# Will this change to a Trainium2 kernel pass its check?

The kernel runs 3 model parts in a row (gte, moonl, ernie) on the 8 cores of one Trainium2 chip. It is written with Tile and Bass and kept as a source tree under src/, which a build step joins into one file. The check builds it, runs it in the instruction-level simulator with the race detector on, and compares the outputs with a reference. The source before the change passes.

## The change

~~~diff
--- a/src/ernie/mlp.py
+++ b/src/ernie/mlp.py
@@ -14,6 +14,8 @@
             for t in range(8):
                 last = pe.matmul(out[:, f], w[:, t, f * 128 : f * 128 + 128], e.h2A[:, t, :], start=t == 0, stop=t == 7)
         last.then_inc(s.ep, 1)
+def pe_down(k):
+    pe, e, s = k.nc.tensor, k.e, k.s
     pe.wait_ge(s.eh, 2)
     y = k.bank.f32(7, 192).rearrange("p (t n) -> p t n", t=8)
     for m in range(8):
@@ -24,6 +26,8 @@
     act, e, s = k.nc.scalar, k.e, k.s
     act.wait_ge(s.ep, GATE)
     act.activation(e.eact[:], k.bank.f32(4, 72), ACT.Silu).then_inc(s.eh, 1)
+def act_part(k):
+    act, e, s = k.nc.scalar, k.e, k.s
     act.wait_ge(s.ep, DOWN)
     act.copy(e.epart[:], k.bank.f32(7, 192)).then_inc(s.ed, 1)
 def dve(k):
--- a/src/moonl/first.py
+++ b/src/moonl/first.py
@@ -70,7 +70,7 @@
         k.fill(1)
     last.then_inc(s.fd, 1)
     keys.pe(k, keys.REST)
-    k.fill(20)
+    k.fill(26)
     side.pe_rows(k)
 def act(k):
     act, m, s = k.nc.scalar, k.m, k.s
--- a/src/schedule.py
+++ b/src/schedule.py
@@ -83,8 +83,8 @@
     m_first.pool(k)
     e_oproj.pool(k)
     m_mlp.pool(k, (0, 1, 2))
+    m_rows.pool(k)
     e_mlp.pool(k)
-    m_rows.pool(k)
     m_rows.pool_done(k)
     for sem, sends in ((s.s_mpart, 3), (s.s_f2, 4), (s.sent, 17)):
         nc.gpsimd.wait_ge(sem, sends * SENT)
@@ -120,6 +120,7 @@
     e_oproj.pe(k)
     e_mlp.pe(k)
     m_rows.pe(k)
+    e_mlp.pe_down(k)
     e_mlp.finish_pe(k)
 def act(k):
     consts.act_loads(k)
@@ -146,6 +147,7 @@
     m_mlp.act_parts(k, (0, 1, 2))
     e_mlp.act(k)
     m_rows.act(k)
+    e_mlp.act_part(k)
     e_mlp.finish_act(k)
 def dve(k):
     k.pid_dve = k.nc.vector.partition_id()
@@ -175,11 +177,11 @@
     e_oproj.dve_rows(k)
     m_mlp.dve_own(k)
     e_oproj.dve_all(k)
-    e_mlp.dve(k)
     m_mlp.dve_sum(k)
     m_mlp.dve_last(k)
+    e_mlp.dve(k)
+    m_rows.dve(k)
     e_mlp.dve_part(k)
-    m_rows.dve(k)
     m_rows.dve_land(k)
     e_mlp.finish_dve(k)
 def run(tc, ins, outs):
~~~

## Review

The diff reorders calls in src/schedule.py for the gpsimd, tensor, scalar and vector engines, and splits two functions of src/ernie/mlp.py. What is the order of calls on gpsimd and tensor in src/schedule.py around the hunks, beginning with the pool function near line 83?

~~~text
$ cat -n src/schedule.py | sed -n '58,137p'
58	def pool(k):
59	    nc, s = k.nc, k.s
60	    consts.pool(k)
61	    g_qkv.pool_fill(k)
62	    g_turn.pool(k)
63	    g_qkv.pool(k, k.g.wkh, k.g.wk, "wk")
64	    g_qkv.pool(k, k.g.wqh, k.g.wq, "wq")
65	    exchange.hello(k)
66	    consts.pool_loads(k)
67	    attention.pool(k, k.ga)
68	    g_attn.pool(k)
69	    g_oproj.pool(k)
70	    m_reorder.pool(k)
71	    m_first.pool_clear(k)
72	    g_mlp.pool(k)
73	    m_inp.pool(k)
74	    m_proj.pool(k)
75	    m_lift.pool(k)
76	    g_rows.pool(k)
77	    g_side.pool_parts(k)
78	    attention.pool(k, k.ma)
79	    e_mlp.clear(k)
80	    g_side.pool_sum(k)
81	    m_attn.pool(k)
82	    m_oproj.pool(k)
83	    m_first.pool(k)
84	    e_oproj.pool(k)
85	    m_mlp.pool(k, (0, 1, 2))
86	    e_mlp.pool(k)
87	    m_rows.pool(k)
88	    m_rows.pool_done(k)
89	    for sem, sends in ((s.s_mpart, 3), (s.s_f2, 4), (s.sent, 17)):
90	        nc.gpsimd.wait_ge(sem, sends * SENT)
91	def pe(k):
92	    k.pid_pe = k.nc.tensor.partition_id()
93	    k.nc.tensor.wait_ge(k.s.ones, 1)
94	    warm.keep(k, 6, 7)
95	    g_turn.pe(k, (0, 1, 2))
96	    g_turn.pe_biases(k)
97	    g_turn.pe_tables(k)
98	    g_qkv.pe(k, 0)
99	    g_turn.pe(k, (3, 4))
100	    g_qkv.pe(k, 1)
101	    g_qkv.pe(k, 2)
102	    g_qkv.pe_values(k)
103	    g_attn.pe(k, k.ga)
104	    g_turn.pe_own(k)
105	    params.pe(k)
106	    g_oproj.pe(k)
107	    g_mlp.pe(k)
108	    m_inp.pe(k)
109	    m_proj.pe(k)
110	    g_rows.pe(k)
111	    g_side.pe_down(k)
112	    e_keys.pe(k, e_keys.EARLY)
113	    m_lift.pe(k)
114	    m_attn.pe(k, k.ma)
115	    m_oproj.pe(k)
116	    k.fill.give(m_mlp.steps(k))
117	    m_first.pe(k)
118	    e_qkv.pe(k)
119	    e_attn.pe(k)
120	    e_oproj.pe(k)
121	    e_mlp.pe(k)
122	    m_rows.pe(k)
123	    e_mlp.finish_pe(k)
124	def act(k):
125	    consts.act_loads(k)
126	    k.nc.scalar.preload_act_table_set("natural_log_exp_and_others")
127	    g_turn.act(k)
128	    g_qkv.act(k)
129	    attention.act(k, k.ga)
130	    g_turn.act_own(k)
131	    g_oproj.act(k)
132	    g_mlp.act(k)
133	    m_inp.act(k)
134	    m_proj.act(k)
135	    g_side.act_parts(k)
136	    e_keys.act(k, e_keys.EARLY)
137	    m_lift.act(k)
~~~

On tensor, e_mlp.pe (121), m_rows.pe (122), e_mlp.finish_pe (123); on gpsimd e_mlp.pool (86) precedes m_rows.pool (87). From the diff's ernie hunks: what do the functions of src/ernie/mlp.py, including clear, pool, dve, dve_part and the finish functions, wait for, signal, read and write?

~~~text
$ cat -n src/ernie/mlp.py | sed -n '1,80p'
1	from src.common import exchange, warm
2	from src.common.exchange import FIRST_GOT
3	from src.common.isa import ACT, ALU
4	from src.common.stream import landed
5	from src.ernie.config import DOWN, FT, GATE, TOTAL, UP
6	def pe(k):
7	    pe, e, s = k.nc.tensor, k.e, k.s
8	    for name in ("ewg", "ewu", "ewd"):
9	        landed(k, pe, name)
10	    pe.wait_ge(s.er3, 2)
11	    for w, bank in ((e.ewg, 4), (e.ewu, 5)):
12	        out = k.bank.f32(bank, 72).rearrange("p (f n) -> p f n", f=FT)
13	        for f in range(FT):
14	            for t in range(8):
15	                last = pe.matmul(out[:, f], w[:, t, f * 128 : f * 128 + 128], e.h2A[:, t, :], start=t == 0, stop=t == 7)
16	        last.then_inc(s.ep, 1)
17	    pe.wait_ge(s.eh, 2)
18	    y = k.bank.f32(7, 192).rearrange("p (t n) -> p t n", t=8)
19	    for m in range(8):
20	        for f in range(FT):
21	            last = pe.matmul(y[:, m, :], e.ewd[:, f, m * 128 : m * 128 + 128], e.ehid[:, f, :], start=f == 0, stop=f == FT - 1)
22	    last.then_inc(s.ep, 1)
23	def act(k):
24	    act, e, s = k.nc.scalar, k.e, k.s
25	    act.wait_ge(s.ep, GATE)
26	    act.activation(e.eact[:], k.bank.f32(4, 72), ACT.Silu).then_inc(s.eh, 1)
27	    act.wait_ge(s.ep, DOWN)
28	    act.copy(e.epart[:], k.bank.f32(7, 192)).then_inc(s.ed, 1)
29	def dve(k):
30	    dve, e, s = k.nc.vector, k.e, k.s
31	    dve.wait_ge(s.ep, UP)
32	    dve.wait_ge(s.eh, 1)
33	    dve.tensor_tensor(e.ehid[:].rearrange("p f n -> p (f n)"), e.eact[:], k.bank.f32(5, 72), op=ALU.mult).then_inc(s.eh, 1)
34	def dve_part(k):
35	    dve, e, s = k.nc.vector, k.e, k.s
36	    dve.wait_ge(s.ed, 1)
37	    dve.tensor_copy(e.parts[:, 0, :], e.epart[:]).then_inc(s.ef, 1)
38	def clear(k):
39	    k.nc.gpsimd.wait_ge(k.s.ko, 2)
40	    k.nc.gpsimd.wait_ge(k.s.qo_d, 1)
41	    k.nc.gpsimd.wait_ge(k.s.qo_a, 1)
42	    k.nc.gpsimd.memset(k.e.x2A[:, 1:8, :], 0.0).then_inc(k.s.ones, 1)
43	    k.nc.gpsimd.memset(k.e.parts[:, 1:8, :], 0.0).then_inc(k.s.ones, 1)
44	    k.nc.gpsimd.wait_ge(k.s.ones, 7)
45	    k.nc.gpsimd.wait_ge(k.s.mz, 2)
46	def pool(k):
47	    e, s = k.e, k.s
48	    k.nc.gpsimd.wait_ge(s.ed, 1)
49	    exchange.to_first(k, [e.parts[:, r, :] for r in range(8)], e.epart[:], s.xf)
50	def finish_pe(k):
51	    pe, e, s = k.nc.tensor, k.e, k.s
52	    warm.keep(k, 6, 0)
53	    pe.wait_ge(s.ef, 2)
54	    pe.wait_ge(s.xf, FIRST_GOT)
55	    for r in range(8):
56	        last = pe.matmul(k.bank.f32(6, 192), k.c.id[:], e.parts[:, r, :], start=r == 0, stop=r == 7)
57	    last.then_inc(s.ep, 1)
58	    pe.wait_ge(s.ey, 1)
59	    for half in range(2):
60	        for t in range(4):
61	            last = pe.transpose(k.bank.bf(4 + half, 512, rows=(0, 24))[:, t * 128 : t * 128 + 128], e.yT[:, 4 * half + t, :], k.c.id[:])
62	        last.then_inc(s.rwp, 1)
63	def finish_dve(k):
64	    dve, e, s = k.nc.vector, k.e, k.s
65	    dve.wait_ge(s.x2A, FIRST_GOT)
66	    dve.wait_ge(s.ep, TOTAL)
67	    out = e.yT[:].rearrange("p t (i r) -> p t i r", i=3)
68	    dve.tensor_tensor(out, k.bank.f32(6, 192).rearrange("p (t i r) -> p t i r", t=8, r=8), e.x2A[:].rearrange("p r (t i) -> p t i r", t=8), op=ALU.add).then_inc(s.ey, 1)
69	    dve.wait_ge(s.rwp, 5)
70	    dve.tensor_copy(e.erows[:, 0:512], k.bank.bf(4, 512, rows=(0, 24))).then_inc(s.done2, 1)
71	def finish_act(k):
72	    act, e, s = k.nc.scalar, k.e, k.s
73	    act.wait_ge(s.rwp, 6)
74	    act.copy(e.erows[:, 512:1024], k.bank.bf(5, 512, rows=(0, 24))).then_inc(s.done2, 1)
~~~

In src/ernie/mlp.py banks 4 and 5 hold gate and up until act line 26 and dve line 33 read them, and bank 7 holds the down product; line 69 waits rwp 5. Hazards: m_rows.pe may overwrite banks 4 or 5 before those reads; rwp, ef and ep counts; gpsimd order. Where are rwp, ef and the other semaphores of these functions used?

~~~text
$ grep -rnE 'import.*rows|as m_rows|as m_mlp|as e_mlp|as m_first|as e_oproj|\.rwp|s\.ef\b|s\.ey\b|s\.ed\b|s\.eh\b|s\.ep\b|s\.xf\b|s\.fd\b' src
src/gte/side.py:88:    last.then_inc(s.rwp, 1)
src/gte/side.py:91:    dve.wait_ge(s.rwp, 2)
src/gte/rows.py:7:    last.then_inc(s.rwp, 1)
src/gte/rows.py:10:    dve.wait_ge(s.rwp, 1)
src/ernie/mlp.py:16:        last.then_inc(s.ep, 1)
src/ernie/mlp.py:17:    pe.wait_ge(s.eh, 2)
src/ernie/mlp.py:22:    last.then_inc(s.ep, 1)
src/ernie/mlp.py:25:    act.wait_ge(s.ep, GATE)
src/ernie/mlp.py:26:    act.activation(e.eact[:], k.bank.f32(4, 72), ACT.Silu).then_inc(s.eh, 1)
src/ernie/mlp.py:27:    act.wait_ge(s.ep, DOWN)
src/ernie/mlp.py:28:    act.copy(e.epart[:], k.bank.f32(7, 192)).then_inc(s.ed, 1)
src/ernie/mlp.py:31:    dve.wait_ge(s.ep, UP)
src/ernie/mlp.py:32:    dve.wait_ge(s.eh, 1)
src/ernie/mlp.py:33:    dve.tensor_tensor(e.ehid[:].rearrange("p f n -> p (f n)"), e.eact[:], k.bank.f32(5, 72), op=ALU.mult).then_inc(s.eh, 1)
src/ernie/mlp.py:36:    dve.wait_ge(s.ed, 1)
src/ernie/mlp.py:37:    dve.tensor_copy(e.parts[:, 0, :], e.epart[:]).then_inc(s.ef, 1)
src/ernie/mlp.py:48:    k.nc.gpsimd.wait_ge(s.ed, 1)
src/ernie/mlp.py:49:    exchange.to_first(k, [e.parts[:, r, :] for r in range(8)], e.epart[:], s.xf)
src/ernie/mlp.py:53:    pe.wait_ge(s.ef, 2)
src/ernie/mlp.py:54:    pe.wait_ge(s.xf, FIRST_GOT)
src/ernie/mlp.py:57:    last.then_inc(s.ep, 1)
src/ernie/mlp.py:58:    pe.wait_ge(s.ey, 1)
src/ernie/mlp.py:62:        last.then_inc(s.rwp, 1)
src/ernie/mlp.py:66:    dve.wait_ge(s.ep, TOTAL)
src/ernie/mlp.py:68:    dve.tensor_tensor(out, k.bank.f32(6, 192).rearrange("p (t i r) -> p t i r", t=8, r=8), e.x2A[:].rearrange("p r (t i) -> p t i r", t=8), op=ALU.add).then_inc(s.ey, 1)
src/ernie/mlp.py:69:    dve.wait_ge(s.rwp, 5)
src/ernie/mlp.py:73:    act.wait_ge(s.rwp, 6)
src/ernie/attn.py:20:        last.then_inc(s.ep, 1)
src/ernie/attn.py:23:    pe.transpose(k.bank.f32(4, 128, rows=(0, COLS)), e.m1[:], k.c.id_f[:]).then_inc(s.ep, 1)
src/ernie/attn.py:27:        pe.matmul(bank(k, part), k.c.ones[:COLS, :], spread(e.dg[:], 1, n), start=False, stop=True, skip_group_check=True).then_inc(s.ep, 1)
src/ernie/attn.py:28:    pe.matmul(new, k.c.ones[:COLS, :], e.dg[:], start=False, stop=True, skip_group_check=True).then_inc(s.ep, 1)
src/ernie/attn.py:33:    last.then_inc(s.ep, 1)
src/ernie/attn.py:39:    last.then_inc(s.ep, 1)
src/ernie/attn.py:44:        act.wait_ge(s.ep, LESS[part])
src/ernie/attn.py:46:    act.wait_ge(s.ep, NEW_LESS)
src/ernie/attn.py:51:        dve.wait_ge(s.ep, SCORES[part])
src/ernie/attn.py:57:    dve.wait_ge(s.ep, MAXIMA)
src/ernie/attn.py:66:    dve.wait_ge(s.ep, SUMS)
src/ernie/attn.py:70:    dve.wait_ge(s.ep, MIXED)
src/ernie/qkv.py:28:    last.then_inc(s.ep, 1)
(61 lines in all)
~~~

The printed 40 of 61 lines show ep, eh, ed and rwp in src/ernie and src/gte, rwp being counted across both; the file of m_rows was not shown. From the same names in the diff: which lines of src/moonl touch rwp, ef, ep, fd or banks?

~~~text
$ grep -rnE '\.rwp|s\.ef\b|s\.ed\b|s\.eh\b|s\.ep\b|s\.xf\b|s\.fd\b|^def |k\.bank\.|bank\(|keep\(|fill' src/moonl
src/moonl/proj.py:8:def pe(k):
src/moonl/proj.py:13:        ps = k.bank.f32(bank, cols.stop - cols.start, rows=(0, 64))
src/moonl/proj.py:19:    pr = k.bank.f32(3, 256).rearrange("p (j n) -> p j n", j=4)
src/moonl/proj.py:20:    pn = k.bank.f32(2, 512).rearrange("p (j n) -> p j n", j=8)
src/moonl/proj.py:32:    pe.transpose(k.bank.bf(5, 64, rows=(64, 96)), m.kr[:], k.c.id[:64, :64]).then_inc(s.ltt, 1)
src/moonl/proj.py:35:        last = pe.transpose(k.bank.bf(6, 128)[:, 64 * t : 64 * t + 64], m.lat[:, t * 128 : t * 128 + 128], k.c.id[:64, :64])
src/moonl/proj.py:40:def act(k):
src/moonl/proj.py:43:    act.activation(m.junk[:], k.bank.f32(1, 256, rows=(0, 64)), ACT.Square, accum_out=m.ss[:]).then_inc(s.la, 1)
src/moonl/proj.py:49:    act.copy(m.krT[64:96, :], k.bank.bf(5, 64, rows=(64, 96))).then_inc(s.lx, 1)
src/moonl/proj.py:51:    act.copy(m.qn[:].rearrange("p j n -> p (j n)"), k.bank.f32(2, 512)).then_inc(s.qx, 1)
src/moonl/proj.py:52:def dve(k):
src/moonl/proj.py:55:    pk = k.bank.f32(4, 32, rows=(0, 64))
src/moonl/proj.py:58:    dve.tensor_scalar(m.lat[:], k.bank.f32(1, 256, rows=(0, 64)), m.ss[:], None, op0=ALU.mult).then_inc(s.la, 1)
src/moonl/proj.py:60:    pl = k.bank.bf(6, 128).rearrange("p (t n) -> p t n", t=2)
src/moonl/proj.py:64:    halves = k.bank.f32(3, 256).rearrange("p (h x n) -> p h x n", h=2, x=2)
src/moonl/proj.py:67:def pool(k):
src/moonl/first.py:15:def normed(k):
src/moonl/first.py:17:def residual(k):
src/moonl/first.py:19:def down(k):
src/moonl/first.py:20:    return k.bank.f32(6, 8 * COLS).rearrange("p (m b n) -> p b m n", m=8, b=len(SLOT))
src/moonl/first.py:21:def columns(ap):
src/moonl/first.py:23:def own(k):
src/moonl/first.py:25:def dve_residual(k, out):
src/moonl/first.py:29:def act_norm(k):
src/moonl/first.py:32:    rms_act(k, 2, 1, own(k), columns(m.fsq[:]), m.frs[:], k.bank.f32(6, FIRST), 8, k.c.eps[:, 1:2])
src/moonl/first.py:33:def pe_squares(k):
src/moonl/first.py:34:    rms_pe(k, 2, 1, columns(k.m.fsq[:]), k.bank.f32(6, FIRST), range(8))
src/moonl/first.py:35:def dve_norm(k):
src/moonl/first.py:42:def pool_send(k):
src/moonl/first.py:46:def pool_clear(k):
src/moonl/first.py:50:def pe(k):
src/moonl/first.py:59:        out = k.bank.f32(b, len(HIDDEN) * COLS).rearrange("p (f b n) -> p f b n", f=len(HIDDEN), b=len(SLOT))
src/moonl/first.py:66:    out = k.bank.f32(6, 8 * COLS).rearrange("p (m c) -> p m c", m=8)
src/moonl/first.py:70:        k.fill(1)
src/moonl/first.py:71:    last.then_inc(s.fd, 1)
src/moonl/first.py:73:    k.fill(20)
src/moonl/first.py:75:def act(k):
src/moonl/first.py:81:    act.activation(m.fact[:], k.bank.f32(4, len(HIDDEN) * COLS), CFG.FUNC).then_inc(s.fa, 1)
src/moonl/first.py:85:def dve(k):
src/moonl/first.py:89:    dve.tensor_tensor(m.fhid[:].rearrange("p f c -> p (f c)"), m.fact[:], k.bank.f32(5, len(HIDDEN) * COLS), op=ALU.mult).then_inc(s.fa, 1)
(105 lines in all)
~~~

The printed lines of src/moonl show no rwp up to first.py; the list stopped at 40 of 105. The diff changes k.fill(20) at src/moonl/first.py:73, followed by side.pe_rows. Which banks does this function use, and what stands after the fill?

~~~text
$ cat -n src/moonl/first.py | sed -n '1,80p'
1	from src.common import exchange
2	from src.common.consts import col
3	from src.common.exchange import GOT
4	from src.common.isa import ALU, BF, F32, cast, spread
5	from src.common.norms import TABLES, rms_act, rms_pe
6	from src.common.stream import landed
7	from src.ernie import keys
8	from src.gte import side
9	from src.moonl.config import CFG, FIRST, HIDDEN
10	from src.moonl.inp import x
11	SLOT = (1, 0, 2, 3)
12	OWN = SLOT.index(0)
13	N = 8 * FIRST
14	COLS = len(SLOT) * FIRST
15	def normed(k):
16	    return k.m.hF[:, :, 0 : N // 2].bitcast(BF).rearrange("p b (t n) -> p b t n", t=8)
17	def residual(k):
18	    return k.m.hF[:, :, N // 2 : N // 2 + N]
19	def down(k):
20	    return k.bank.f32(6, 8 * COLS).rearrange("p (m b n) -> p b m n", m=8, b=len(SLOT))
21	def columns(ap):
22	    return ap.rearrange("p (t n) -> p t n", t=8)
23	def own(k):
24	    return columns(residual(k)[:, OWN])
25	def dve_residual(k, out):
26	    dve = k.nc.vector
27	    for a, b in ((0, 6), (6, 8)):
28	        dve.tensor_tensor(own(k)[:, a:b], out[:, a:b, 0:FIRST], x(k, a, b - 1)[:, :, 0:FIRST], op=ALU.add).then_inc(k.s.fx, 1)
29	def act_norm(k):
30	    act, m, s = k.nc.scalar, k.m, k.s
31	    act.wait_ge(s.fx, 2)
32	    rms_act(k, 2, 1, own(k), columns(m.fsq[:]), m.frs[:], k.bank.f32(6, FIRST), 8, k.c.eps[:, 1:2])
33	def pe_squares(k):
34	    rms_pe(k, 2, 1, columns(k.m.fsq[:]), k.bank.f32(6, FIRST), range(8))
35	def dve_norm(k):
36	    dve, m, s = k.nc.vector, k.m, k.s
37	    dve.wait_ge(s.fx, 2)
38	    dve.tensor_tensor(columns(m.fxg[:]), own(k), cast(col(k, "moonl_g_m"), FIRST), op=ALU.mult).then_inc(s.ng, 1)
39	    dve.wait_ge(s.ng, 4)
40	    dve.wait_ge(s.nr, 4)
41	    dve.tensor_tensor(normed(k)[:, OWN], columns(m.fxg[:]), spread(m.frs[:], 1, 8), op=ALU.mult).then_inc(s.fh, 1)
42	def pool_send(k):
43	    m, s = k.m, k.s
44	    k.nc.gpsimd.wait_ge(s.fh, 1)
45	    exchange.to_die(k, [(x, m.hF[:, SLOT.index(x)], m.hF[:, OWN], s.xf1) for x in range(1, 4)], s.sent)
46	def pool_clear(k):
47	    k.nc.gpsimd.wait_ge(k.s.op, 1)
48	    k.nc.gpsimd.memset(k.m.mwd[:, 5], 0.0).then_inc(k.s.mz, 1)
49	    k.nc.gpsimd.memset(k.m.land1[:].bitcast(F32), 0.0).then_inc(k.s.mz, 1)
50	def pe(k):
51	    pe, m, s = k.nc.tensor, k.m, k.s
52	    for name in ("mwg", "mwu", "mwd"):
53	        landed(k, pe, name)
54	    pe.wait_ge(s.fh, 1)
55	    pe.wait_ge(s.xf1, 3 * GOT)
56	    for w, b in ((m.mwg, 4), (m.mwu, 5)):
57	        if b == 5:
58	            keys.copied(k, pe, keys.LAST[-1])
59	        out = k.bank.f32(b, len(HIDDEN) * COLS).rearrange("p (f b n) -> p f b n", f=len(HIDDEN), b=len(SLOT))
60	        for f, first in enumerate(HIDDEN):
61	            for t in range(8):
62	                last = pe.matmul(out[:, f], w[:, t, first : first + 128], normed(k)[:, :, t, :], start=t == 0, stop=t == 7)
63	        last.then_inc(s.fg, 1)
64	    side.pe_squares(k)
65	    pe.wait_ge(s.fa, 2)
66	    out = k.bank.f32(6, 8 * COLS).rearrange("p (m c) -> p m c", m=8)
67	    for f in range(len(HIDDEN)):
68	        for i in range(8):
69	            last = pe.matmul(out[:, i], m.mwd[:, f, i * 128 : i * 128 + 128], m.fhid[:, f, :], start=f == 0 and i == 0, stop=f == len(HIDDEN) - 1 and i == 7)
70	        k.fill(1)
71	    last.then_inc(s.fd, 1)
72	    keys.pe(k, keys.REST)
73	    k.fill(20)
74	    side.pe_rows(k)
75	def act(k):
76	    act, m, s = k.nc.scalar, k.m, k.s
77	    keys.act(k, keys.LAST)
78	    act.preload_act_table(CFG.FUNC)
79	    side.act_squares(k)
80	    act.wait_ge(s.fg, 1)
~~~

Banks 4, 5 and 6 are used by src/moonl/first.py lines 20, 81 and 89, as the grep of src/moonl showed. From the diff's k.fill and schedule.py:116: where is m_mlp.steps defined, and where does every rows module that schedule.py names come from?

~~~text
$ grep -rnE 'class Fill|def give|def steps|def __call__|m_rows|m_mlp|pe_rows|dve_land|pool_done|import .*(rows|mlp|side)|\.fill\b' src
src/gte/side.py:81:def pe_rows(k):
src/gte/mlp.py:1:from src.common import exchange, fill, mlp, norms, warm
src/gte/mlp.py:6:from src.gte import side
src/ernie/attn.py:17:            k.fill(1)
src/ernie/attn.py:21:    k.fill(6)
src/ernie/attn.py:24:    k.fill(4)
src/ernie/attn.py:29:    k.fill(5)
src/ernie/attn.py:36:        k.fill(1)
src/ernie/attn.py:40:    k.fill.to(96)
src/ernie/qkv.py:18:    k.fill(6)
src/ernie/qkv.py:27:            k.fill.beat(t, 5)
src/ernie/qkv.py:29:    k.fill(3)
src/ernie/qkv.py:32:    k.fill(2)
src/ernie/oproj.py:18:    k.fill(100)
src/ernie/oproj.py:23:    k.fill(24)
src/ernie/oproj.py:28:    k.fill.rest()
src/moonl/first.py:8:from src.gte import side
src/moonl/first.py:70:        k.fill(1)
src/moonl/first.py:73:    k.fill(20)
src/moonl/first.py:74:    side.pe_rows(k)
src/moonl/mlp.py:1:from src.common import exchange, mlp, norms
src/moonl/mlp.py:6:def steps(k):
src/moonl/rows.py:22:def dve_land(k):
src/moonl/rows.py:31:def pool_done(k):
src/moonl/oproj.py:8:from src.gte import side
src/schedule.py:8:from src.ernie import mlp as e_mlp
src/schedule.py:14:from src.gte import mlp as g_mlp
src/schedule.py:18:from src.gte import rows as g_rows
src/schedule.py:19:from src.gte import side as g_side
src/schedule.py:26:from src.moonl import mlp as m_mlp
src/schedule.py:31:from src.moonl import rows as m_rows
src/schedule.py:85:    m_mlp.pool(k, (0, 1, 2))
src/schedule.py:87:    m_rows.pool(k)
src/schedule.py:88:    m_rows.pool_done(k)
src/schedule.py:116:    k.fill.give(m_mlp.steps(k))
src/schedule.py:122:    m_rows.pe(k)
src/schedule.py:142:    m_mlp.act_up(k, (0,))
src/schedule.py:144:    m_mlp.act_up(k, (1, 2))
src/schedule.py:146:    m_mlp.act_parts(k, (0, 1, 2))
src/schedule.py:148:    m_rows.act(k)
(51 lines in all)
~~~

Fill is given m_mlp.steps (schedule.py:116); first.py:70 runs one step per HIDDEN entry and line 73 twenty, before side.pe_rows. Moving six steps forward could block the tensor engine or overwrite a bank. On scalar and vector, what stands before and after m_mlp.act_up, act_parts, dve_sum and dve_last?

~~~text
$ cat -n src/schedule.py | sed -n '124,187p'
124	def act(k):
125	    consts.act_loads(k)
126	    k.nc.scalar.preload_act_table_set("natural_log_exp_and_others")
127	    g_turn.act(k)
128	    g_qkv.act(k)
129	    attention.act(k, k.ga)
130	    g_turn.act_own(k)
131	    g_oproj.act(k)
132	    g_mlp.act(k)
133	    m_inp.act(k)
134	    m_proj.act(k)
135	    g_side.act_parts(k)
136	    e_keys.act(k, e_keys.EARLY)
137	    m_lift.act(k)
138	    attention.act(k, k.ma)
139	    m_oproj.act(k)
140	    m_first.act(k)
141	    e_qkv.act(k)
142	    m_mlp.act_up(k, (0,))
143	    e_attn.act(k)
144	    m_mlp.act_up(k, (1, 2))
145	    e_oproj.act(k)
146	    m_mlp.act_parts(k, (0, 1, 2))
147	    e_mlp.act(k)
148	    m_rows.act(k)
149	    e_mlp.finish_act(k)
150	def dve(k):
151	    k.pid_dve = k.nc.vector.partition_id()
152	    g_turn.dve(k)
153	    g_qkv.dve(k)
154	    attention.dve(k, k.ga)
155	    params.dve(k)
156	    g_oproj.dve(k)
157	    g_mlp.dve(k)
158	    m_inp.dve(k)
159	    g_side.dve_hidden(k)
160	    m_proj.dve(k)
161	    g_rows.dve(k)
162	    e_keys.dve(k, e_keys.EARLY)
163	    m_lift.dve(k)
164	    attention.dve(k, k.ma)
165	    m_oproj.dve(k)
166	    m_first.dve(k)
167	    e_qkv.dve(k)
168	    g_side.dve_rows(k)
169	    m_mlp.dve_up(k, (0,))
170	    e_qkv.dve_turn(k)
171	    e_attn.dve(k)
172	    e_attn.dve_mix(k)
173	    m_mlp.dve_up(k, (1, 2))
174	    e_oproj.dve(k)
175	    e_oproj.dve_rows(k)
176	    m_mlp.dve_own(k)
177	    e_oproj.dve_all(k)
178	    e_mlp.dve(k)
179	    m_mlp.dve_sum(k)
180	    m_mlp.dve_last(k)
181	    e_mlp.dve_part(k)
182	    m_rows.dve(k)
183	    m_rows.dve_land(k)
184	    e_mlp.finish_dve(k)
185	def run(tc, ins, outs):
186	    nc = tc.nc
187	    k = SimpleNamespace(tc=tc, nc=nc, ins=ins, outs=outs, s=sems.make(tc), bank=arena.Banks(nc), tables=consts.tables(nc), fill=fill.Fill())
~~~

The file list shows fill used in src/ernie/qkv.py, attn.py and oproj.py, and src/moonl/mlp.py importing src.common.mlp. Following k.fill and m_mlp.steps: where in src/common do the steps yield?

~~~text
$ grep -rnE 'yield|next\(|wait_ge.*(mlp|up|gate|down)|def (steps|up|down|act_up|give|rest|to|beat|pe|act|dve|__call__|__init__)|for .* in .*(steps|UNITS|parts|spans|hid)|bank\.(f32|bf)' src/common
src/common/params.py:2:def pe(k):
src/common/params.py:6:    pe.transpose(k.bank.bf(2, NROWS), c.par_rows[:], c.id[:NROWS, :NROWS]).then_inc(s.pcp, 1)
src/common/params.py:9:        last = pe.matmul(k.bank.f32(3, 1, at=j), c.ecs_rep[0:1, j].rearrange("p e x -> p (e x)"), c.ones[0:1, 0:1], start=True, stop=True)
src/common/params.py:11:def dve(k):
src/common/params.py:17:    dve.tensor_copy(c.par[:], k.bank.bf(2, NROWS)).then_inc(s.pcd, 1)
src/common/params.py:19:    dve.tensor_copy(c.ecs[:], k.bank.f32(3, 2)).then_inc(s.pcd, 1)
src/common/warm.py:4:        k.nc.tensor.matmul(k.bank.f32(bank, 512).rearrange("p (x n) -> p x n", x=4), k.c.ones[:], spread(k.c.ones[:], 1, 4), start=True, stop=True)
src/common/arena.py:23:    def __init__(self, nc):
src/common/mlp.py:5:    return k.bank.f32(b, n, at=j * n)
src/common/mlp.py:7:    return k.bank.f32(b, len(cfg.GROUPS[g]) * SLOTS * cfg.TOK)
src/common/mlp.py:9:    return k.bank.f32(cfg.DOWN + slot, cfg.KT * cfg.TOK)
src/common/mlp.py:10:def up_steps(k, cfg, xp, wg, wu, g, g0):
src/common/mlp.py:22:                yield
src/common/mlp.py:23:def up_act(k, cfg, buf, g, g0):
src/common/mlp.py:30:def up_dve(k, cfg, buf, hid, g, g0):
src/common/mlp.py:33:    dve.wait_ge(s.up, g0 + g + 1)
src/common/mlp.py:37:def down_steps(k, cfg, hid, wd, g0):
src/common/mlp.py:50:                    yield
src/common/consts.py:27:def act_loads(k):
src/common/fill.py:2:    for _ in steps:
src/common/fill.py:6:        next(steps)
src/common/fill.py:8:    def __init__(self):
src/common/fill.py:10:    def give(self, steps):
src/common/fill.py:12:    def __call__(self, n):
src/common/fill.py:14:            self.taken += next(self.steps, self) is not self
src/common/fill.py:15:    def beat(self, i, every):
src/common/fill.py:17:    def to(self, n):
src/common/fill.py:19:    def rest(self):
src/common/attention.py:2:def pe(k, a):
src/common/attention.py:41:def act(k, a):
src/common/attention.py:51:def dve(k, a):
src/common/exchange.py:7:def to_all(k, dst, src, arrived, sent, kind, pattern, **sizes):
src/common/exchange.py:12:def to_partner(k, dst, src, arrived, sent):
src/common/exchange.py:17:def to_die(k, moves, sent):
src/common/exchange.py:27:def to_first(k, slots, src, arrived):
src/common/norms.py:9:def act_rstd(k, total, count, eps, n, rs):
~~~

In schedule.py act_up(0) at 142 precedes e_attn.act, act_up(1,2) at 144 follows it, and dve_rows at 168 precedes dve_up(0). The grep pointed to up_steps and down_steps in src/common/mlp.py, lines 10 to 50. What do the steps wait for, in which banks do they write, and where does each yield fall?

~~~text
$ cat -n src/common/mlp.py | sed -n '1,60p'
1	from src.common.isa import ALU
2	SLOTS = 4
3	def bank(k, cfg, b, j):
4	    n = SLOTS * cfg.TOK
5	    return k.bank.f32(b, n, at=j * n)
6	def whole(k, cfg, b, g):
7	    return k.bank.f32(b, len(cfg.GROUPS[g]) * SLOTS * cfg.TOK)
8	def out(k, cfg, slot):
9	    return k.bank.f32(cfg.DOWN + slot, cfg.KT * cfg.TOK)
10	def up_steps(k, cfg, xp, wg, wu, g, g0):
11	    pe, s = k.nc.tensor, k.s
12	    if g >= 2:
13	        pe.wait_ge(s.hd, g0 + g - 1)
14	    for w, b, sem in ((wg, g % 2, s.gt), (wu, 2 + g % 2, s.up)):
15	        for j, f in enumerate(cfg.GROUPS[g]):
16	            first = cfg.TILES[f]
17	            dst = bank(k, cfg, b, j).rearrange("p (s n) -> p s n", s=SLOTS)
18	            for t in range(cfg.KT):
19	                last = pe.matmul(dst, w[:, t, first : first + 128], xp[:, :, t, :], start=t == 0, stop=t == cfg.KT - 1)
20	                if t == cfg.KT - 1 and f == cfg.GROUPS[g][-1]:
21	                    last.then_inc(sem, 1)
22	                yield
23	def up_act(k, cfg, buf, g, g0):
24	    act, s = k.nc.scalar, k.s
25	    src = whole(k, cfg, g % 2, g)
26	    act.wait_ge(s.gt, g0 + g + 1)
27	    if g >= 2:
28	        act.wait_ge(s.hd, g0 + g - 1)
29	    act.activation(buf[:, g % 2, : src.shape[1]], src, cfg.FUNC).then_inc(s.ga, 1)
30	def up_dve(k, cfg, buf, hid, g, g0):
31	    dve, s = k.nc.vector, k.s
32	    src, tiles = whole(k, cfg, 2 + g % 2, g), cfg.GROUPS[g]
33	    dve.wait_ge(s.up, g0 + g + 1)
34	    dve.wait_ge(s.ga, g0 + g + 1)
35	    dst = hid[:, tiles[0] : tiles[-1] + 1, :].rearrange("p m n -> p (m n)")
36	    dve.tensor_tensor(dst, buf[:, g % 2, : src.shape[1]], src, op=ALU.mult).then_inc(s.hd, 1)
37	def down_steps(k, cfg, hid, wd, g0):
38	    pe, s = k.nc.tensor, k.s
39	    for slot in cfg.ORDER:
40	        ps = out(k, cfg, slot)
41	        for g, tiles in enumerate(cfg.GROUPS):
42	            if slot == cfg.ORDER[0]:
43	                pe.wait_ge(s.hd, g0 + (max(g + 1, len(cfg.GROUPS) - 1) if cfg.DOWN < 4 else g + 1))
44	            for f in tiles:
45	                for m in range(cfg.KT):
46	                    last = pe.matmul(ps[:, m * cfg.TOK : (m + 1) * cfg.TOK], wd[:, f, m * 128 : (m + 1) * 128], hid[:, f, slot * cfg.TOK : (slot + 1) * cfg.TOK],
47	                                     start=f == 0 and m == 0, stop=f == len(cfg.TILES) - 1 and m == cfg.KT - 1)
48	                    if f == len(cfg.TILES) - 1 and m == cfg.KT - 1:
49	                        last.then_inc(s.dn, 1)
50	                    yield
51	def part_act(k, cfg, part, j, d0):
52	    act, s = k.nc.scalar, k.s
53	    x = cfg.ORDER[j]
54	    act.wait_ge(s.dn, d0 + j + 1)
55	    act.copy(part[:, x - 1], out(k, cfg, x)).then_inc(s.pt, 1)
56	def own_dve(k, cfg, x, u, d0):
57	    k.nc.vector.wait_ge(k.s.dn, d0 + SLOTS)
58	    k.nc.vector.tensor_tensor(u, x, out(k, cfg, 0), op=ALU.add).then_inc(k.s.su, 1)
59	def sum_dve(k, cfg, x, recv, u, arrived, u0):
60	    dve, s = k.nc.vector, k.s
~~~

common/mlp.py lines 10 to 22: group g writes gate to bank g%2 and up to bank 2+g%2, waiting only from group 2 on (hd); so an early step may write banks 0 to 3 unguarded. The first.py:74 call follows the fill. Which bank does side.pe_rows write, what does it wait for, and when is it read?

~~~text
$ cat -n src/gte/side.py | sed -n '36,95p'
36	    out = k.bank.f32(0, 6 * COLS).rearrange("p (m c) -> p m c", m=6)
37	    for m in range(6):
38	        for f in range(6):
39	            last = pe.matmul(out[:, m], g.wd[:, f, m * 128 : m * 128 + 128], g.hidS[:, f, :], start=f == 0, stop=f == 5)
40	    last.then_inc(s.dn, 1)
41	def act_parts(k):
42	    act, g, s = k.nc.scalar, k.g, k.s
43	    act.wait_ge(s.dn, RUN)
44	    act.copy(g.partS[:].rearrange("p x (m n) -> p x m n", m=6), down(k)[:, 1:4])
45	    act.copy(g.ownS[:], down(k)[:, 0]).then_inc(s.pt, 1)
46	def pool_parts(k):
47	    g, s = k.g, k.s
48	    k.nc.gpsimd.wait_ge(s.pt, PART)
49	    exchange.to_die(k, [(x, g.psumS[:, x - 1], g.partS[:, x - 1], s.xps) for x in range(1, 4)], s.sent)
50	def received(k):
51	    return k.g.psumS[:].rearrange("p x (t n) -> p x t n", t=6)
52	def pool_sum(k):
53	    pool, g, s = k.nc.gpsimd, k.g, k.s
54	    pool.wait_ge(s.no, norms.X1F)
55	    pool.wait_ge(s.xps, 3 * GOT)
56	    for j, more in enumerate((g.ownS[:], received(k)[:, 0], received(k)[:, 1])):
57	        if j:
58	            pool.wait_ge(s.su, SUMS + j)
59	        pool.tensor_tensor(g.x1F[:], g.x1F[:], more, op=ALU.add).then_inc(s.su, 1)
60	def dve_total(k):
61	    k.nc.vector.wait_ge(k.s.su, SUMS + 3)
62	    norms.ln_dve_sum(k, k.g.x1F[:], received(k)[:, 2], k.g.zbS[:], k.g.zS[:])
63	def sums(k):
64	    return k.bank.f32(6, SIDE, at=256), k.bank.f32(1, SIDE, at=256)
65	def pe_mean(k):
66	    norms.ln_pe_mean(k, [(k.s.zb, 3, k.g.zbS[:])], sums(k)[0])
67	def dve_center(k):
68	    norms.ln_dve_center(k, 2, 3, k.g.zS[:], k.g.cS[:], sums(k)[0])
69	def act_squares(k):
70	    norms.ln_act_squares(k, 2, k.g.cS[:], k.g.sqS[:])
71	def pool_gain(k):
72	    norms.ln_pool(k, 2, 3, k.g.cS[:], k.g.xgS[:], col(k, "gte_g_m"))
73	def pe_squares(k):
74	    norms.ln_pe_squares(k, 2, 3, k.g.sqS[:], sums(k)[1])
75	def act_rstd(k):
76	    norms.ln_act_rstd(k, 2, 3, 768, k.g.rsS[:], sums(k)[1], k.c.eps[:, 0:1])
77	def dve_out(k):
78	    norms.ln_dve_out(k, 2, 3, k.g.cS[:], k.g.xgS[:], k.g.rsS[:], col(k, "gte_b_m"), ((k.g.y0S[:], slice(0, SIDE)),))
79	def turned(k):
80	    return k.bank.bf(3, 768, rows=(0, SIDE))
81	def pe_rows(k):
82	    pe, s = k.nc.tensor, k.s
83	    pe.wait_ge(s.kev_a, len(keys.ON_ACT))
84	    pe.wait_ge(s.kev_d, len(keys.ON_DVE))
85	    pe.wait_ge(s.no, norms.Y0S)
86	    for t in range(6):
87	        last = pe.transpose(turned(k)[:, t * 128 : t * 128 + 128], k.g.y0S[:, t, :], k.c.id[:])
88	    last.then_inc(s.rwp, 1)
89	def dve_rows(k):
90	    dve, g, s = k.nc.vector, k.g, k.s
91	    dve.wait_ge(s.rwp, 2)
92	    dve.tensor_copy(g.rows[64:80], turned(k)).then_inc(s.rw, 1)
93	    dve.wait_ge(s.rw, 2)
94	    dve.tensor_copy(g.land0[:, 0, :], g.rows[:]).then_inc(s.rw, 1)
95	def pool_rows(k):
~~~

side.pe_rows writes bank 3 (line 80) after waiting kev_a, kev_d and no; dve_rows reads it after rwp 2. common/mlp.py:14 puts group 1's up in bank 3 without a wait. What are the banks of keys LAST and REST?

~~~text
$ grep -rnE '\bGROUPS ?=|^HIDDEN ?=|\bevery\b|^(REST|LAST|EARLY|ON_ACT|ON_DVE|BANKS?|[A-Z, ]*HIDDEN)\b.*=|bank\.bf\(|bank\.f32\([A-Za-z]|s\.rwp, [34]\)|def turned' src
src/gte/side.py:10:    return k.bank.f32(bank, len(HIDDEN) * COLS)
src/gte/side.py:79:def turned(k):
src/gte/side.py:80:    return k.bank.bf(3, 768, rows=(0, SIDE))
src/gte/turn.py:15:    return k.bank.bf(6 + j, 640)
src/gte/turn.py:31:        last = pe.transpose(k.bank.bf(4, 2, at=2 * part), k.c.b_rows[:, 128 * part : 128 * part + 128], k.c.id[:2, :2])
src/gte/turn.py:45:        last = pe.transpose(k.bank.bf(1, 480)[:, 80 * t : 80 * t + 80], g.xo[:, t * 128 : t * 128 + 128], k.c.id[:80, :80])
src/gte/turn.py:67:    nc.vector.tensor_copy(c.qkb[:], k.bank.bf(4, 4)).then_inc(s.par, 1)
src/gte/turn.py:77:    k.nc.scalar.copy(k.g.xoT[:].rearrange("p t n -> p (t n)"), k.bank.bf(1, 480)).then_inc(k.s.own, 1)
src/gte/config.py:6:HIDDEN = [128 * f for f in range(6)]
src/gte/config.py:7:GROUPS = [(0, 1), (2, 3), (4, 5)]
src/gte/config.py:11:CFG = SimpleNamespace(KT=KT, TOK=MAIN, TILES=HIDDEN, GROUPS=GROUPS, FUNC=FUNC, DOWN=4, ORDER=(1, 2, 3, 0))
src/gte/rows.py:6:        last = pe.transpose(k.bank.bf(7, 768, rows=(0, 64))[:, t * 128 : t * 128 + 128], g.y0M[:, t, :], k.c.id[:])
src/gte/rows.py:11:    dve.tensor_copy(g.rows[0:64], k.bank.bf(7, 768, rows=(0, 64))).then_inc(s.rw, 1)
src/gte/qkv.py:4:BANKS = ((4, 5), (6, 7), (0, 1))
src/gte/qkv.py:7:    return k.bank.f32(BANKS[b][part], 320)
src/gte/qkv.py:10:    return k.bank.f32(bank, 192 * len(tiles)).rearrange("p (t n) -> p t n", n=192)
src/gte/oproj.py:9:    return k.bank.f32(bank, 80), k.bank.f32(bank, 80, at=80)
src/gte/oproj.py:36:def turned(k):
src/gte/oproj.py:37:    return k.bank.bf(2, 480).rearrange("p (t n) -> p t n", t=6)
src/ernie/mlp.py:12:        out = k.bank.f32(bank, 72).rearrange("p (f n) -> p f n", f=FT)
src/ernie/mlp.py:61:            last = pe.transpose(k.bank.bf(4 + half, 512, rows=(0, 24))[:, t * 128 : t * 128 + 128], e.yT[:, 4 * half + t, :], k.c.id[:])
src/ernie/mlp.py:70:    dve.tensor_copy(e.erows[:, 0:512], k.bank.bf(4, 512, rows=(0, 24))).then_inc(s.done2, 1)
src/ernie/mlp.py:74:    act.copy(e.erows[:, 512:1024], k.bank.bf(5, 512, rows=(0, 24))).then_inc(s.done2, 1)
src/ernie/attn.py:7:    return k.bank.f32(b, COLS * n).rearrange("p (t c) -> p t c", c=COLS)
src/ernie/oproj.py:26:        last = pe.transpose(k.bank.bf(4, 1024, rows=(0, 3))[:, t * 128 : t * 128 + 128], e.eh2[:, t, :], k.c.id[:])
src/ernie/oproj.py:31:        last = pe.transpose(k.bank.bf(6, 192)[:, 24 * t : 24 * t + 24], e.h2R[:, t * 128 : t * 128 + 128], k.c.id[:24, :24])
src/ernie/oproj.py:56:    dve.tensor_copy(e.hrow[:], k.bank.bf(4, 1024, rows=(0, 3))).then_inc(s.er3, 1)
src/ernie/oproj.py:60:    dve.tensor_copy(e.h2A[:].rearrange("p t n -> p (t n)"), k.bank.bf(6, 192)).then_inc(s.er3, 1)
src/ernie/keys.py:2:GROUPS = [list(range(g, min(g + 4, 66))) for g in range(0, 66, 4)]
src/ernie/keys.py:3:EARLY, LATE, LAST, REST = range(8), range(8, 12), range(12, 16), range(16, len(GROUPS))
src/ernie/keys.py:4:BANKS = {EARLY: (4, 5, 6, 7), LATE: (2, 3, 4, 7), LAST: (2, 3, 7, 5), REST: (4,)}
src/ernie/keys.py:5:ON_DVE = (0, 2, 4, 6, 9, 11, 13, 15)
src/ernie/keys.py:6:ON_ACT = tuple(g for g in range(len(GROUPS)) if g not in ON_DVE)
src/ernie/keys.py:13:    return k.bank.f32(where(g)[0], 128 * len(GROUPS[g]))
src/moonl/proj.py:13:        ps = k.bank.f32(bank, cols.stop - cols.start, rows=(0, 64))
src/moonl/proj.py:32:    pe.transpose(k.bank.bf(5, 64, rows=(64, 96)), m.kr[:], k.c.id[:64, :64]).then_inc(s.ltt, 1)
src/moonl/proj.py:35:        last = pe.transpose(k.bank.bf(6, 128)[:, 64 * t : 64 * t + 64], m.lat[:, t * 128 : t * 128 + 128], k.c.id[:64, :64])
src/moonl/proj.py:49:    act.copy(m.krT[64:96, :], k.bank.bf(5, 64, rows=(64, 96))).then_inc(s.lx, 1)
src/moonl/proj.py:60:    pl = k.bank.bf(6, 128).rearrange("p (t n) -> p t n", t=2)
src/moonl/first.py:59:        out = k.bank.f32(b, len(HIDDEN) * COLS).rearrange("p (f b n) -> p f b n", f=len(HIDDEN), b=len(SLOT))
(62 lines in all)
~~~

keys.py puts LAST in banks 2, 3, 7, 5 and REST in bank 4; moonl's GROUPS, beat's rule and m_rows' banks were beyond the printed lines and stay open. Fill calls in src/ernie/qkv.py follow side.pe_rows. How many steps do they add before a wait orders the vector engine's bank 3 read in dve_rows?

~~~text
$ cat -n src/ernie/qkv.py | sed -n '1,60p'
1	from src.common.consts import col
2	from src.common.isa import ACT, ALU, cast, spread
3	from src.common.norms import EH6, act_rstd
4	from src.common.stream import landed
5	from src.ernie.config import PROJ, SWAP
6	def act(k):
7	    act, e, s = k.nc.scalar, k.e, k.s
8	    act.wait_ge(s.y3, 1)
9	    act.activation(e.esq[:], e.x6[:], ACT.Square).then_inc(s.nq, 1)
10	    act.wait_ge(s.ns, 10)
11	    act_rstd(k, k.bank.f32(7, 6), 1024, k.c.eps[:, 1:2], 6, e.ers[:])
12	def pe(k):
13	    pe, e, s = k.nc.tensor, k.e, k.s
14	    pe.wait_ge(s.nq, 7)
15	    for t in range(8):
16	        last = pe.matmul(k.bank.f32(7, 6).rearrange("p (s n) -> p s n", s=2), k.c.ones[:], e.esq[:, :, t, :], start=t == 0, stop=t == 7)
17	    last.then_inc(s.ns, 1)
18	    k.fill(6)
19	    for name in ("ewk", "ewv", "ewq"):
20	        landed(k, pe, name)
21	    pe.wait_ge(s.no, EH6)
22	    ps = k.bank.f32(4, 60).rearrange("p (j s n) -> p j s n", j=10, s=2)
23	    for j in range(10):
24	        w, first = ((e.ewq, 128 * j), (e.ewk, 0), (e.ewv, 0))[max(0, j - 7)]
25	        for t in range(8):
26	            last = pe.matmul(ps[:, j], w[:, t, first : first + 128], e.eh6[:, :, t, :], start=t == 0, stop=t == 7)
27	            k.fill.beat(t, 5)
28	    last.then_inc(s.ep, 1)
29	    k.fill(3)
30	    pe.wait_ge(s.er, 1)
31	    pe.matmul(k.bank.f32(5, 54), k.c.swap_f[:], e.qk[:, 0:9].rearrange("p j n -> p (j n)"), start=True, stop=True).then_inc(s.ep, 1)
32	    k.fill(2)
33	def dve(k):
34	    dve, e, s = k.nc.vector, k.e, k.s
35	    dve.wait_ge(s.y3, 1)
36	    dve.tensor_tensor(e.exg[:], e.x6[:], spread(cast(col(k, "ernie_g_a"), 3), 1, 2), op=ALU.mult).then_inc(s.ng, 1)
37	    dve.wait_ge(s.ng, 7)
38	    dve.wait_ge(s.nr, 7)
39	    dve.tensor_tensor(e.eh6[:], e.exg[:], spread(e.ers[:].rearrange("p (s n) -> p s n", s=2), 2, 8), op=ALU.mult).then_inc(s.no, 1)
40	def dve_turn(k):
41	    dve, e, s = k.nc.vector, k.e, k.s
42	    dve.wait_ge(s.ep, PROJ)
43	    dve.tensor_copy(e.qk[:].rearrange("p j n -> p (j n)"), k.bank.f32(4, 60)).then_inc(s.er, 1)
44	    dve.wait_ge(s.er, 1)
45	    dve.tensor_scalar(e.et[:], e.qk[:, 0:9], k.c.ecs[:, 0:1], None, op0=ALU.mult).then_inc(s.er, 1)
46	    dve.wait_ge(s.er, 2)
47	    dve.wait_ge(s.ep, SWAP)
48	    dve.scalar_tensor_tensor(e.eq6[:].rearrange("p j n -> p (j n)"), k.bank.f32(5, 54), k.c.ecs[:, 1:2], e.et[:].rearrange("p j n -> p (j n)"), op0=ALU.mult, op1=ALU.add).then_inc(s.er, 1)
~~~

qkv.py shows fill(6), a beat in each of ten j loops, and fill(3) before line 30's er wait, and EH6 comes from dve line 39, ahead of dve_rows. beat's rule, moonl's GROUPS and HIDDEN, and m_rows' banks remain unprinted. Does the check report unordered accesses to bank 3?

## Verdict

1. The change splits the ernie MLP around m_rows, reorders vector and gpsimd calls, and raises first.py:73 from 20 to 26 fill steps.
2. side.pe_rows (side.py:81-88) transposes into bank 3; dve_rows (89-92) reads it. schedule.py:167-170 puts that read after e_qkv.dve and before dve_turn.
3. common/mlp.py:10-22 sends group 1's up product to bank 3; its only hd wait is for g >= 2. With likely two tiles per group and KT 8, gate 0, up 0 and gate 1 take 16 steps each, so step 49 writes bank 3.
4. The tensor engine is ordered behind dve_rows by qkv.py:30 (er, incremented at line 43). Line 21's EH6 wait is met by line 39, before dve_rows.
5. With likely six HIDDEN tiles and one beat per j, the old count before line 30 is 6+20+6+10+3 = 45, below 49. The new count is 6+26+6+10+3 = 51: steps 49 to 51, at line 29, overwrite bank 3 with no ordering against the read. This risk weighs most and likely fires.
6. Keys LAST also used banks 2 and 3; first.py:58 and 65 precede the fills and likely close that.
7. Open: m_rows' banks against banks 4, 5 and 7, and its waits. Its lines were not read; a clash there would likely be a data race too. The gpsimd and vector reorders showed no cycle in the lines read, but m_rows' and dve_last's waits remain open.

Forecast: data race.

## The check

~~~text
tile_stack_gte_moonl_ernie.py: 46 modules, 2116 lines
E   concourse.bass_interp.WorkerRaceCondition: Worker process crashed during simulation: 2 (exit code 1), 3 (exit code 1), 4 (exit code 1), 5 (exit code 1), 6 (exit code 1), 7 (exit code 1)
E   Worker 2 raised bass_rust.PsumBankConflict: PSUM bank conflict (core 1): PE WRITE(banks) and the earlier DVE READ(banks) both use PSUM bank 3, partitions 0-31, and nothing orders them: the earlier instruction is DVE instruction #150 and engine PE is only synchronized with DVE instructions through #149. Two engines may not access one 2048-byte PSUM bank within the same 32-partition quadrant at the same time, reads included and whether or not their bytes overlap (here partitions 0-15 on DVE and 0-127 on PE): the bank is one single-ported RAM per partition and the hardware does not arbitrate. On trn2 the NEFF runs to completion and NRT reports TRAINIUM_NC_ERROR_TYPE_PSUM_COLLISION (NRT_EXEC_COMPLETED_WITH_ERR, code 1004), a colliding read can return corrupted data and a colliding Activation or DVE write is mostly dropped; measured for every pairing of a PE write, an Activation read or write and a DVE read or write in one block, clean across quadrants and across banks. Order the two with a semaphore wait, or put them on different banks. (neuron-cc's scheduler fences such pairs, in a 
E   Prior Instruction I-10522 : DVE TensorCopy wait:S[rwp]>=2 out=[dt.bfloat16@timed_kernel/rows_144_set+49152:[[768, 16], [1, 768]]] in=[dt.bfloat16@banks_set+3072:[[8192, 16], [1, 768]]]  update:S[rw]++1 layer=timed_kernel
E   Current Instruction I-9377 :  PE Matmult out=[dt.float32@banks_set+1536:[[4096, 128], [1, 256]]] in=[dt.bfloat16@timed_kernel/h2_215_set:[[2048, 128], [512, 4], [1, 64]], dt.bfloat16@timed_kernel/mwu_180_set+256:[[5632, 128], [1, 128]]] start_tensor_calc=True stop_tensor_calc=False tile_size=(128, 128) tile_position=(0, 0)  layer=timed_kernel
E   Prior READ AP: PhysicalAccessPattern(ap=[[8192, 16], [1, 768]], offset=3072, dtype=dt.bfloat16, dynamic_ap_info=None, memref='banks', memsetref='banks_set', shape_register=None, bass_ap=None)
E   Current WRITE AP: PhysicalAccessPattern(ap=[[4096, 128], [1, 256]], offset=1536, dtype=dt.float32, dynamic_ap_info=None, memref='banks', memsetref='banks_set', shape_register=None, bass_ap=None)
E   Prior Instruction Traceback:
E     File "test_sim_stack_gte_moonl_ernie.py", line 1161, in test_tile_stack_gte_moonl_ernie
E       _rtest()
E     File "test_sim_stack_gte_moonl_ernie.py", line 867, in test_tile_stack_gte_moonl_ernie
E       _ret = tile_stack_gte_moonl_ernie_kernel(tc, ins, outs)
E     File "src/main.py:6, in tile_stack_gte_moonl_ernie_kernel
E       schedule__run(tc, ins, outs)
E     File "src/schedule.py:198, in schedule__run
E       program(k)
E     File "src/schedule.py:170, in schedule__dve
E       gte_side__dve_rows(k)
E     File "src/gte/side.py:92, in gte_side__dve_rows
E       dve.tensor_copy(g.rows[64:80], gte_side__turned(k)).then_inc(s.rw, 1)
E   Current Instruction Traceback:
E     File "test_sim_stack_gte_moonl_ernie.py", line 1161, in test_tile_stack_gte_moonl_ernie
E       _rtest()
E     File "test_sim_stack_gte_moonl_ernie.py", line 867, in test_tile_stack_gte_moonl_ernie
E       _ret = tile_stack_gte_moonl_ernie_kernel(tc, ins, outs)
E     File "src/main.py:6, in tile_stack_gte_moonl_ernie_kernel
E       schedule__run(tc, ins, outs)
E     File "src/schedule.py:198, in schedule__run
E       program(k)
E     File "src/schedule.py:118, in schedule__pe
E       ernie_qkv__pe(k)
E     File "src/ernie/qkv.py:29, in ernie_qkv__pe
E       k.fill(3)
E     File "src/common/fill.py:14, in __call__
E       self.taken += next(self.steps, self) is not self
E     File "src/moonl/mlp.py:11, in moonl_mlp__steps
E       yield from common_mlp__up_steps(k, moonl_config__CFG, m.h2[:], m.mwg, m.mwu, g, moonl_mlp__G0)
E     File "src/common/mlp.py:19, in common_mlp__up_steps
E       last = pe.matmul(dst, w[:, t, first : first + 128], xp[:, :, t, :], start=t == 0, stop=t == cfg.KT - 1)
E   (The other workers' errors are in this exception's `raised`, and on stderr.)
1 failed
~~~

## Finding the cause

The check names bank 3: the tensor engine's matmul from qkv.py:29 fill(3) against the vector read at side.py:92, synchronized only through the instruction before it. That read increments rw. Who else increments, waits on or clears rw, and does any wait already hold the tensor engine behind it?

~~~text
$ grep -rnE '\.rw\b|"rw"|\brw\b' src
src/gte/side.py:92:    dve.tensor_copy(g.rows[64:80], turned(k)).then_inc(s.rw, 1)
src/gte/side.py:93:    dve.wait_ge(s.rw, 2)
src/gte/side.py:94:    dve.tensor_copy(g.land0[:, 0, :], g.rows[:]).then_inc(s.rw, 1)
src/gte/side.py:96:    k.nc.gpsimd.wait_ge(k.s.rw, 2)
src/gte/rows.py:11:    dve.tensor_copy(g.rows[0:64], k.bank.bf(7, 768, rows=(0, 64))).then_inc(s.rw, 1)
src/gte/rows.py:13:    k.nc.gpsimd.wait_ge(k.s.rw, 1)
src/ernie/keys.py:27:            pe.wait_ge(s.rw, 1)
src/moonl/rows.py:21:    k.nc.vector.tensor_copy(k.m.mrows[:, 0:512], half(k, 0)).then_inc(k.s.rw, 1)
src/moonl/rows.py:24:    dve.wait_ge(s.rw, 4)
src/moonl/rows.py:26:    dve.tensor_copy(landing(k, 0), m.mrows[:]).then_inc(s.rw, 1)
src/moonl/rows.py:28:    k.nc.gpsimd.wait_ge(k.s.rw, 4)
src/moonl/rows.py:33:    pool.wait_ge(s.rw, 5)
src/schedule.py:55:    nc.sync.wait_ge(s.rw, 3)
src/common/sems.py:12:    "rwp", "rw", "rwa",
~~~

The verdict left m_rows' banks against banks 4, 5 and 7 open, and the message names only bank 3. Following m_rows in schedule.py to src/moonl/rows.py: which banks does its tensor function write, and what do its functions wait for and signal?

~~~text
$ cat -n src/moonl/rows.py | sed -n '1,45p'
1	from src.common import exchange
2	from src.common.exchange import FIRST_GOT
3	from src.moonl.mlp import P0
4	def landing(k, r):
5	    return k.m.land1[64 * (r // 4) : 64 * (r // 4) + 64, r % 4, :]
6	def half(k, x):
7	    return k.bank.bf(2 + x, 512, rows=(0, 64))
8	def pe(k):
9	    pe, m, s = k.nc.tensor, k.m, k.s
10	    pe.wait_ge(s.pt, P0 + 3)
11	    pe.wait_ge(s.y1, 1)
12	    for x in range(2):
13	        for t in range(4):
14	            last = pe.transpose(half(k, x)[:, t * 128 : t * 128 + 128], m.y1T[:, 4 * x + t, :], k.c.id[:])
15	        last.then_inc(s.rwp, 1)
16	def act(k):
17	    k.nc.scalar.wait_ge(k.s.rwp, 4)
18	    k.nc.scalar.copy(k.m.mrows[:, 512:1024], half(k, 1)).then_inc(k.s.rwa, 1)
19	def dve(k):
20	    k.nc.vector.wait_ge(k.s.rwp, 3)
21	    k.nc.vector.tensor_copy(k.m.mrows[:, 0:512], half(k, 0)).then_inc(k.s.rw, 1)
22	def dve_land(k):
23	    dve, m, s = k.nc.vector, k.m, k.s
24	    dve.wait_ge(s.rw, 4)
25	    dve.wait_ge(s.rwa, 1)
26	    dve.tensor_copy(landing(k, 0), m.mrows[:]).then_inc(s.rw, 1)
27	def pool(k):
28	    k.nc.gpsimd.wait_ge(k.s.rw, 4)
29	    k.nc.gpsimd.wait_ge(k.s.rwa, 1)
30	    exchange.to_first(k, [landing(k, r) for r in range(8)], k.m.mrows[:], k.s.l1)
31	def pool_done(k):
32	    pool, s = k.nc.gpsimd, k.s
33	    pool.wait_ge(s.rw, 5)
34	    pool.wait_ge(s.l1, FIRST_GOT)
35	    pool.sem_inc(s.done1, 1)
~~~

The traceback shows the step comes from moonl_mlp__steps at src/moonl/mlp.py:11. Which groups and order do steps, dve_sum, dve_last and pool in that file follow, and what do they wait for?

~~~text
$ cat -n src/moonl/mlp.py | sed -n '1,50p'
1	from src.common import exchange, mlp, norms
2	from src.common.exchange import GOT
3	from src.common.isa import ALU
4	from src.moonl.config import CFG
5	G0, D0, P0, U0 = 4, 5, 4, 6
6	def steps(k):
7	    pe, m, s = k.nc.tensor, k.m, k.s
8	    pe.wait_ge(s.no, norms.H2)
9	    pe.wait_ge(s.xx2, 3 * GOT)
10	    for g in range(len(CFG.GROUPS)):
11	        yield from mlp.up_steps(k, CFG, m.h2[:], m.mwg, m.mwu, g, G0)
12	    yield from mlp.down_steps(k, CFG, m.mhid, m.mwd, G0)
13	def act_up(k, groups, back=True):
14	    k.nc.scalar.preload_act_table(CFG.FUNC)
15	    for g in groups:
16	        mlp.up_act(k, CFG, k.m.mact, g, G0)
17	    if back:
18	        k.nc.scalar.preload_act_table_set(norms.TABLES)
19	def act_parts(k, runs):
20	    for j in runs:
21	        mlp.part_act(k, CFG, k.m.mpart, j, D0)
22	def dve_up(k, groups):
23	    for g in groups:
24	        mlp.up_dve(k, CFG, k.m.mact, k.m.mhid, g, G0)
25	def dve_own(k):
26	    mlp.own_dve(k, CFG, k.m.x2[:].rearrange("p t n -> p (t n)"), k.m.mu[:], D0)
27	def dve_sum(k):
28	    m, s = k.m, k.s
29	    mlp.sum_dve(k, CFG, m.mu[:], m.mrecv, m.mu[:], (s.xp2_1, s.xp2_2, s.xp2_3), U0 + 1)
30	def dve_last(k):
31	    dve, m, s = k.nc.vector, k.m, k.s
32	    x = CFG.ORDER[2]
33	    dve.wait_ge(s.su, U0 + 3)
34	    dve.wait_ge((s.xp2_1, s.xp2_2, s.xp2_3)[x - 1], GOT)
35	    dve.tensor_tensor(m.y1T[:].rearrange("p t n -> p (t n)"), m.mu[:], m.mrecv[:, x - 1], op=ALU.add).then_inc(s.y1, 1)
36	def pool(k, runs):
37	    m, s = k.m, k.s
38	    for j in runs:
39	        x = CFG.ORDER[j]
40	        k.nc.gpsimd.wait_ge(s.pt, P0 + j + 1)
41	        exchange.to_die(k, [(x, m.mrecv[:, x - 1], m.mpart[:, x - 1], (s.xp2_1, s.xp2_2, s.xp2_3)[x - 1])], s.s_mpart)
~~~

The traceback passes through src/common/fill.py:14, and beat's rule was left open. Under which condition does beat take a step, and what do the other methods of fill.py do?

~~~text
$ cat -n src/common/fill.py | sed -n '1,25p'
1	def run(steps):
2	    for _ in steps:
3	        pass
4	def some(steps, n):
5	    for _ in range(n):
6	        next(steps)
7	class Fill:
8	    def __init__(self):
9	        self.give(iter(()))
10	    def give(self, steps):
11	        self.steps, self.taken = steps, 0
12	    def __call__(self, n):
13	        for _ in range(n):
14	            self.taken += next(self.steps, self) is not self
15	    def beat(self, i, every):
16	        self(i % every == every - 1)
17	    def to(self, n):
18	        self(n - self.taken)
19	    def rest(self):
20	        run(self.steps)
~~~

The group size and KT of moonl decide at which step bank 3 is first written, and were left open. What do GROUPS, HIDDEN, TILES, KT and DOWN hold in src/moonl/config.py?

~~~text
$ grep -rnE 'HIDDEN|GROUPS|TILES|KT|DOWN|CFG' src/moonl/config.py
3:KT, TOK = 8, 64
4:HIDDEN = [128 * f for f in range(5)] + [576]
5:GROUPS = [(0, 1), (2, 3), (4, 5)]
10:CFG = SimpleNamespace(KT=KT, TOK=TOK, TILES=HIDDEN, GROUPS=GROUPS, FUNC=FUNC, DOWN=0, ORDER=(1, 3, 2, 0))
~~~

HIDDEN has six tiles, groups of two, KT 8 and beat takes one step per j, so step 49 first writes bank 3 and line 29 ends at step 51. m_rows uses banks 2 and 3. With six more steps taken, can the fills of src/ernie/attn.py pass step 96 before the vector engine's dve_up(1, 2)?

~~~text
$ cat -n src/ernie/attn.py | sed -n '1,60p'
1	from src.common.isa import ACT, ALU, AX, spread
2	from src.common.stream import landed
3	from src.ernie.config import COLS, LESS, MAXIMA, MIXED, NEW_LESS, NK, SCALE, SCORES, SEQ, SPLIT, SUMS
4	PARTS = ((6, 0, SPLIT), (7, SPLIT, NK - SPLIT))
5	def bank(k, part):
6	    b, _, n = PARTS[part]
7	    return k.bank.f32(b, COLS * n).rearrange("p (t c) -> p t c", c=COLS)
8	def pe(k):
9	    pe, e, s = k.nc.tensor, k.e, k.s
10	    pe.wait_ge(s.er, 3)
11	    new = k.bank.f32(5, COLS)
12	    for j in range(SEQ):
13	        q = e.eq6[:, 0:8, j]
14	        pe.matmul(new[:, 8 * j : 8 * j + 8], e.eq6[:, 8, j : j + 1].to_broadcast([128, 128]), q, start=j == 0, stop=j == SEQ - 1)
15	    for part, (_, first, n) in enumerate(PARTS):
16	        for t in range(n):
17	            k.fill(1)
18	            for j in range(SEQ):
19	                last = pe.matmul(bank(k, part)[:, t, 8 * j : 8 * j + 8], e.kT[:, 11 * j + first + t, :], e.eq6[:, 0:8, j], start=t == 0 and j == 0, stop=t == n - 1 and j == SEQ - 1)
20	        last.then_inc(s.ep, 1)
21	    k.fill(6)
22	    pe.wait_ge(s.em, 4)
23	    pe.transpose(k.bank.f32(4, 128, rows=(0, COLS)), e.m1[:], k.c.id_f[:]).then_inc(s.ep, 1)
24	    k.fill(4)
25	    pe.wait_ge(s.em, 6)
26	    for part, (_, _, n) in enumerate(PARTS):
27	        pe.matmul(bank(k, part), k.c.ones[:COLS, :], spread(e.dg[:], 1, n), start=False, stop=True, skip_group_check=True).then_inc(s.ep, 1)
28	    pe.matmul(new, k.c.ones[:COLS, :], e.dg[:], start=False, stop=True, skip_group_check=True).then_inc(s.ep, 1)
29	    k.fill(5)
30	    pe.wait_ge(s.ew, 2)
31	    for t in range(NK):
32	        last = pe.matmul(k.bank.f32(4, COLS), k.c.ones[:], e.pT[:, t, :], start=t == 0, stop=t == NK - 1)
33	    last.then_inc(s.ep, 1)
34	    landed(k, pe, "vc")
35	    for j in range(SEQ):
36	        k.fill(1)
37	        for t in range(NK):
38	            last = pe.matmul(k.bank.f32(6, COLS)[:, 8 * j : 8 * j + 8], e.vc[:, j, t, :], e.pT[:, t, 8 * j : 8 * j + 8], start=t == 0, stop=t == NK - 1)
39	    last.then_inc(s.ep, 1)
40	    k.fill.to(96)
41	def act(k):
42	    act, e, s = k.nc.scalar, k.e, k.s
43	    for part, (_, first, n) in enumerate(PARTS):
44	        act.wait_ge(s.ep, LESS[part])
45	        act.activation(e.pT[:, first : first + n, :], bank(k, part), ACT.Exp, scale=SCALE).then_inc(s.ew, 1)
46	    act.wait_ge(s.ep, NEW_LESS)
47	    act.activation(e.pn[:], k.bank.f32(5, COLS), ACT.Exp, scale=SCALE).then_inc(s.ew, 1)
48	def dve(k):
49	    dve, e, s = k.nc.vector, k.e, k.s
50	    for part, dst in enumerate((e.m1, e.m2)):
51	        dve.wait_ge(s.ep, SCORES[part])
52	        dve.tensor_reduce(dst[:], bank(k, part).rearrange("p t c -> p c t"), axis=AX.X, op=ALU.max).then_inc(s.em, 1)
53	    dve.wait_ge(s.em, 1)
54	    dve.tensor_tensor(e.m1[:], e.m1[:], k.bank.f32(5, COLS), op=ALU.max).then_inc(s.em, 1)
55	    dve.wait_ge(s.em, 3)
56	    dve.tensor_tensor(e.m1[:], e.m1[:], e.m2[:], op=ALU.max).then_inc(s.em, 1)
57	    dve.wait_ge(s.ep, MAXIMA)
58	    dve.tensor_reduce(e.m3[:], k.bank.f32(4, 128, rows=(0, COLS)), axis=AX.X, op=ALU.max).then_inc(s.em, 1)
59	    dve.wait_ge(s.em, 5)
60	    dve.tensor_scalar(e.dg[:], k.c.id[:COLS, :COLS], e.m3[:], -1.0, op0=ALU.mult, op1=ALU.mult).then_inc(s.em, 1)
~~~

Now m_rows.pe stands before ernie's down product on the tensor engine, and dve_last before e_mlp.dve on the vector engine, so shared SBUF bytes matter. Where are mrows, y1T, ehid, eact, epart and parts placed, and which of them share memory?

~~~text
$ grep -rnE '"?(mrows|y1T|ehid|eact|epart|parts|mu|mrecv|yT|erows)"? ?[:=(,]|["'"'"'](mrows|y1T|ehid|eact|epart|parts|yT|erows)|[ .](mrows|y1T|ehid|eact|epart|yT|erows)\b.*=.*(tile|place|at|arena)' src
src/gte/side.py:41:def act_parts(k):
src/gte/side.py:46:def pool_parts(k):
src/ernie/plan.py:5:KEEP = {**stack(LATER, LATER + 2 * KB, ("h2R", (24, 1024), BF)), **stack(LATER + 2 * KB, LATER + 5 * KB, ("parts", (P, 8, 192), BF)), **stack(LATER + 5 * KB, LATER + 6 * KB, ("x2A", (P, 8, 24), F32))}
src/ernie/plan.py:18:    ("eact", (P, 72), F32), ("ehid", (P, 3, 24), BF), ("epart", (P, 192), BF), ("yT", (P, 8, 24), BF),
src/ernie/plan.py:20:ROWS = stack(moonl.ACT["mhid"][0], moonl.ACT["mpart"][0], ("erows", (24, 1024), BF))
src/moonl/mlp.py:19:def act_parts(k, runs):
src/moonl/mlp.py:29:    mlp.sum_dve(k, CFG, m.mu[:], m.mrecv, m.mu[:], (s.xp2_1, s.xp2_2, s.xp2_3), U0 + 1)
src/moonl/plan.py:18:    ("mact", (P, 2, 512), F32), ("mhid", (P, 6, 256), BF), ("mpart", (P, 3, 512), BF), ("mrecv", (P, 3, 512), BF), ("y1T", (P, 8, 64), BF),
src/moonl/plan.py:20:LATE = {**stack(ACT["xg2"][0], ACT["rs2"][0], ("mu", (P, 512), F32)), **stack(ACT["mact"][0], ACT["mhid"][0], ("mrows", (64, 1024), BF)),
src/moonl/plan.py:21:        **stack(ACT["mpart"][0], ACT["mrecv"][0], ("sq2", (P, 8, 64), BF)), **stack(ACT["mrecv"][0], ACT["y1T"][0], ("mixT", (P, 8, 64), BF))}
src/schedule.py:77:    g_side.pool_parts(k)
src/schedule.py:136:    g_side.act_parts(k)
src/schedule.py:147:    m_mlp.act_parts(k, (0, 1, 2))
~~~

The attention fills before line 40 add eleven part steps if NK is 11, then 6, 4, 5 and SEQ, staying likely below 96 after 53, and k.fill.to(96) at line 40 then ends at step 96 and does not pass it. mrows lies from mact to mhid. Where does src/ernie/plan.py place eact, ehid and epart?

~~~text
$ cat -n src/ernie/plan.py | sed -n '1,30p'
1	from src.common.arena import END, KB, LAST, W0, W1, W2, W3, stack
2	from src.common.isa import BF, F32, P
3	from src.moonl import plan as moonl
4	LATER = moonl.KEEP["latA"][0]
5	KEEP = {**stack(LATER, LATER + 2 * KB, ("h2R", (24, 1024), BF)), **stack(LATER + 2 * KB, LATER + 5 * KB, ("parts", (P, 8, 192), BF)), **stack(LATER + 5 * KB, LATER + 6 * KB, ("x2A", (P, 8, 24), F32))}
6	KEYS = stack(W0, W1, ("kc", (P, 6, 11, 128), BF))
7	QUERIES = stack(W0, W0 + 22 * KB, ("ewq", (P, 8, 1024), BF), ("ewu", (P, 8, 384), BF))
8	GATE = stack(W0 + 22 * KB, W1, ("ewg", (P, 8, 384), BF))
9	CACHE = stack(W3, W3 + 34 * KB, ("kT", (P, 66, 128), BF), ("vc", (P, 6, 11, 128), BF))
10	SMALL = stack(W2 + 22 * KB, W3, ("ewk", (P, 8, 128), BF), ("ewv", (P, 8, 128), BF), ("ewd", (P, 3, 1024), BF), ("hrow", (3, 1024), BF))
11	OUT = stack(W3 + 34 * KB, END, ("ewo", (P, 8, 1024), BF))
12	PARTNER = stack(moonl.BASE, moonl.ACT["x2"][0], ("x6", (P, 2, 8, 3), BF), ("xoR", (P, 8, 3), F32))
13	ACTS = stack(
14	    moonl.FIRST_END, LAST,
15	    ("esq", (P, 2, 8, 3), BF), ("exg", (P, 2, 8, 3), F32), ("ers", (P, 6), F32), ("eh6", (P, 2, 8, 3), BF), ("qk", (P, 10, 6), F32), ("et", (P, 9, 6), F32), ("eq6", (P, 9, 6), BF),
16	    ("m1", (P, 48), F32), ("m2", (P, 48), F32), ("m3", (48, 1), F32), ("dg", (48, 48), BF), ("pT", (P, 11, 48), BF), ("pn", (P, 48), F32), ("pvn", (P, 48), F32), ("tot", (P, 48), F32),
17	    ("emix", (P, 48), BF), ("xoS", (P, 8, 3), F32), ("ex2", (P, 8, 3), F32), ("esq2", (P, 8, 3), BF), ("exg2", (P, 8, 3), F32), ("ers2", (P, 3), F32), ("eh2", (P, 8, 3), BF), ("h2A", (P, 8, 24), BF),
18	    ("eact", (P, 72), F32), ("ehid", (P, 3, 24), BF), ("epart", (P, 192), BF), ("yT", (P, 8, 24), BF),
19	)
20	ROWS = stack(moonl.ACT["mhid"][0], moonl.ACT["mpart"][0], ("erows", (24, 1024), BF))
21	PLAN = {**KEEP, **KEYS, **QUERIES, **GATE, **CACHE, **SMALL, **OUT, **PARTNER, **ACTS, **ROWS}
~~~

The placements in src/ernie/plan.py are needed beside those of src/moonl/plan.py lines 18 to 21, which the grep named. Which offsets hold moonl's ACT stack, mrows and y1T, and do they meet ernie's eact, ehid or epart?

~~~text
$ cat -n src/moonl/plan.py | sed -n '1,30p'
1	from src.common.arena import ACTS, BEYOND, END, KB, LAND, LAND_END, W1, W2, W3, stack
2	from src.common.isa import BF, F32, P
3	KEEP = stack(LAND + 16 * KB, LAND_END, ("land1", (P, 4, 1024), BF), ("latA", (P, 8, 2, 64), BF), ("krA", (96, 8, 64), BF), ("qA", (96, 8, 128), BF))
4	MLP = {**stack(W1, W2, ("mwd", (P, 6, 1024), BF)), **stack(W2, W3, ("mwg", (P, 8, 704), BF), ("mwu", (P, 8, 704), BF))}
5	OUT = stack(W3 + 34 * KB, END, ("mwo", (P, 8, 1024), BF))
6	IN = stack(W3, W3 + 34 * KB, ("wq9", (P, 9, 12, 128), BF), ("wkv", (P, 8, 288), BF), ("lift", (P, 2, 2, 128), BF), ("tab", (64, 2, 16), BF), ("tab8", (64, 2, 8, 16), BF))
7	BASE = ACTS + 1152 + 768 + 1536
8	ATT = stack(
9	    BASE, BEYOND,
10	    ("msq", (P, 6, 64), BF), ("mxg", (P, 8, 64), F32), ("mrs", (P, 64), F32), ("h", (P, 8, 64), BF), ("csT", (P, 2, 64), BF), ("qn", (P, 8, 64), BF), ("qr", (P, 2, 2, 64), BF),
11	    ("mt", (P, 4, 2, 64), F32), ("kt", (64, 4, 16), F32), ("ss", (64, 1), F32), ("junk", (64, 256), BF), ("lat", (64, 256), BF), ("kr", (64, 32), BF), ("latT", (P, 2, 64), BF),
12	    ("krT", (96, 64), BF), ("latP", (P, 2, 512), BF), ("mq", (P, 2, 512), BF), ("mk", (P, 2, 512), BF), ("mv", (P, 4, 2, 65), BF), ("mpT", (P, 2, 4, 512), BF),
13	    ("mdiag", (P, 8, 128), BF), ("mmx", (P, 8), F32), ("mrc", (P, 2, 4), F32), ("mix", (P, 4, 128), BF),
14	)
15	ACT = stack(
16	    BASE, BEYOND,
17	    ("mixR", (64, 8, 128), BF), ("x2", (P, 8, 64), F32), ("xg2", (P, 8, 64), F32), ("rs2", (P, 64), F32), ("h2", (P, 4, 8, 64), BF),
18	    ("mact", (P, 2, 512), F32), ("mhid", (P, 6, 256), BF), ("mpart", (P, 3, 512), BF), ("mrecv", (P, 3, 512), BF), ("y1T", (P, 8, 64), BF),
19	)
20	LATE = {**stack(ACT["xg2"][0], ACT["rs2"][0], ("mu", (P, 512), F32)), **stack(ACT["mact"][0], ACT["mhid"][0], ("mrows", (64, 1024), BF)),
21	        **stack(ACT["mpart"][0], ACT["mrecv"][0], ("sq2", (P, 8, 64), BF)), **stack(ACT["mrecv"][0], ACT["y1T"][0], ("mixT", (P, 8, 64), BF))}
22	FIRST = stack(BEYOND, BEYOND + 768 + 1536, ("hF", (P, 4, 36), F32), ("frecv", (P, 3, 2, 24), BF), ("fact", (P, 72), F32), ("fhid", (P, 6, 12), BF), ("fpart", (P, 4, 24), BF), ("fu", (P, 2, 24), F32))
23	FIRST_END = FIRST["fu"][0] + 192
24	FIRST_NORM = stack(FIRST["fact"][0], FIRST["fhid"][0], ("fsq", (P, 24), BF), ("fxg", (P, 24), F32), ("frs", (P, 3), F32))
25	PLAN = {**KEEP, **MLP, **OUT, **IN, **ATT, **ACT, **LATE, **FIRST, **FIRST_NORM}
~~~

The plans place mrows, mu and y1T between BASE and BEYOND or inside moonl's ACT, while eact, ehid and epart lie in a stack that starts at FIRST_END, so no sharing showed; bank 3 is what remains. Does a wait for rw 2 in src/ernie/qkv.py order fill(3) behind the read at side.py:92?

The message names PSUM bank 3: the vector copy at side.py:92 reads the rows transposed by side.pe_rows, and the tensor matmul from qkv.py:29 writes there unordered. moonl/config.py gives two tiles per group and KT 8, so gate 0, up 0 and gate 1 take 48 steps and step 49 is the first in bank 3 (common/mlp.py:14). Six steps at first.py:70, 20 at line 73, 6 at qkv.py:18, ten beats and 3 gave 45 before the er wait at qkv.py:30, which follows the vector read. The change of line 73 to 26 makes it 51, so steps 49 to 51 run before that wait; line 21's EH6 orders the tensor engine behind the vector engine only up to the instruction before the read.

~~~diff
--- a/src/ernie/qkv.py
+++ b/src/ernie/qkv.py
@@ -26,6 +26,7 @@
             last = pe.matmul(ps[:, j], w[:, t, first : first + 128], e.eh6[:, :, t, :], start=t == 0, stop=t == 7)
             k.fill.beat(t, 5)
     last.then_inc(s.ep, 1)
+    pe.wait_ge(s.rw, 2)
     k.fill(3)
     pe.wait_ge(s.er, 1)
     pe.matmul(k.bank.f32(5, 54), k.c.swap_f[:], e.qk[:, 0:9].rearrange("p j n -> p (j n)"), start=True, stop=True).then_inc(s.ep, 1)
~~~

The check likely passes. rw reaches 2 with side.py:92, after rows.py:11, both on the vector engine, and that copy needs nothing later from the tensor engine. Step 49 is then ordered behind the read, and the 26 fills and the ernie reordering stay.

~~~text
tile_stack_gte_moonl_ernie.py: 46 modules, 2117 lines
Relative error of output 0 in the simulator: 3.686e-03
Relative error of output 1 in the simulator: 6.474e-03
Relative error of output 2 in the simulator: 8.266e-03
1 passed
~~~

## Why

Raising k.fill from 20 to 26 at src/moonl/first.py:73 moved moonl's up steps forward on the tensor engine. Steps 49 to 64 write group 1's up product to PSUM bank 3, where side.pe_rows had put the rows that the vector engine copies out at src/gte/side.py:92. By count, k.fill(3) at src/ernie/qkv.py:29 ended at step 45 before the change, ahead of the er wait, and at step 51 after it. The failing run reported a PsumBankConflict on bank 3 between that fill and that copy. With only a wait for rw 2 added before the fill, the check passed.

In these runs, the order failed where fill steps reached bank 3 before a wait put the tensor engine behind that copy, and held where er or rw was waited on before step 49.

Read before the verdict: src/schedule.py:58-137, src/ernie/mlp.py:1-80, src/moonl/first.py:1-80, src/schedule.py:124-187, src/common/mlp.py:1-60, src/gte/side.py:36-95, src/ernie/qkv.py:1-60.
